# Will this change to a Trainium2 kernel pass its check?

The kernel runs 3 model parts in a row (gemma1b, dsv2, olmo1) on the 8 cores of one Trainium2 chip. It is written with Tile and Bass and kept as a source tree under src/, which a build step joins into one file. The check builds it, runs it in the instruction-level simulator with the race detector on, and compares the outputs with a reference. The source before the change passes.

## The change

~~~diff
--- a/src/dsv2/out.py
+++ b/src/dsv2/out.py
@@ -31,7 +31,7 @@
         t = mm(k, k.banks.acc(bank, 128, 1), sb["x2_sq"][:, m, _cols(g)], sb["ones"][:, 0:1], m == 0, m == 1, mark=m == 1)
     k.dve.wait(t)
     a = k.banks.free[bank] = copy(k.dve, sb["xg_src"].bitcast(F32)[:, g, 128:129], k.banks.acc(bank, 128, 1))
-    before = [k.m["y0b", 2], k.m["y0_rows", 2].read] if g else []
+    before = [k.m["y0b", 2]] if g else []
     k.m["xg", g] = k.exchange.gather(sb[f"xg{g}"].bitcast(I32)[:], sb["xg_src"].bitcast(I32)[:, g, :], "R p c -> S p R c", after=[a, k.m["xg_src", g], *before])
 def token_scales(k, g, bank):
     sb = k.sb
--- a/src/schedule.py
+++ b/src/schedule.py
@@ -69,7 +69,6 @@
     attend.softmax(k, (2, 3))
     qkv.values(k, 2)
     turn_x.own_x(k, 6)
-    inputs.load_down(k, 0, 2, k.pe.last)
     attend.turn_probs(k, 0, 4)
     attend.turn_probs(k, 1, 5)
     attend.mix(k, 7)
@@ -85,9 +84,9 @@
     act_tables.use(k, "gelu")
 def stream_for_dsv2(k):
     done = [k.m["x1", 2], k.m["y_attn"]]
-    d_inputs.load_tiles(k, "w_q", 4, 10, k.m["hT", 0])
-    inputs.load_down(k, 2, 7)
-    d_inputs.load_tiles(k, "w_q", 10, 16)
+    inputs.load_down(k, 0, 3, k.m["hT", 0])
+    inputs.load_down(k, 3, 7)
+    d_inputs.load_tiles(k, "w_q", 4, 16)
     d_inputs.load_tiles(k, "w_lift", 0, 4)
     d_inputs.load_tiles(k, "w_o", 0, 16)
     d_inputs.pad(k, done)
@@ -105,11 +104,12 @@
             fold.fold_tile(k, "wkv", i)
     for j in range(7):
         up(1, j)
-        if j > 1:
-            fold.fold_tile(k, "wq", 2 * j - 4), fold.fold_tile(k, "wq", min(2 * j - 3, 8))
-    gemma1b_down(k, 0, (4, 5, 6))
-    act_tables.use(k, "exp")
-    gemma1b_down(k, 1, (7, 4, 5))
+    act_tables.use(k, "exp")
+    for n, bank in enumerate((4, 5, 6, 7, 4, 5)):
+        mlp.down_part(k, n // 3, n % 3, bank, n % 3 == 1)
+        for i in {0: (0, 1), 1: (2, 3), 3: (4, 5), 4: (6, 7)}.get(n, ()):
+            fold.fold_tile(k, "wq", i)
+    fold.fold_tile(k, "wq", 8)
     fold.fold_lift(k)
     late(0), late(1), late(2)
     finish.start(k, 0, 7)
@@ -156,7 +156,6 @@
     project.latents(k, 1, 4)
     project.rotate_keys(k, 1, 3)
     queries(k, 1, (5, 6, 7))
-    finish.rows(k, 1, (0, 1))
     lift_half(k, 0, (4, 5, 2, 3))
     d_attend.scores(k, 0, 0, 6)
     d_attend.scores(k, 0, 1, 7)
@@ -178,7 +177,6 @@
     d_attend.turn_probs(k, 1, 1, 3)
     d_attend.mix(k, 1, 0, 6)
     d_attend.mix(k, 1, 1, 7)
-    finish.rows(k, 2, (0, 1))
     turn_keys(k, (2, 3), 1, 2, 3)
     d_out.w_o(k, 0, 4)
     d_out.residual(k, 0, 4)
@@ -190,15 +188,14 @@
     d_out.residual(k, 1, 5)
     turn_keys(k, (6, 7), 5)
     d_out.send(k, 1, 1)
-    turn_keys(k, (6, 7), 6, 7)
+    finish.rows(k, 1, (2, 3))
     o_project.prepare(k)
     d_mlp.zero_rows(k)
 def stream_for_olmo1(k):
     for i in range(3):
         for k0 in (0, 8):
             o_inputs.load_projection(k, i, k0, k0 + 8, ())
-    for part in (2, 3, 4):
-        o_inputs.load_values(k, part, k.m["keys read", part] if part < 4 else k.m["y0_rows", 2].read)
+    o_inputs.load_values(k, 2, k.m["keys read", 2])
 def dsv2_mlp_and_olmo1(k):
     up = lambda g, j: d_mlp.up_tile(k, g, j, UP[j % 2])
     def down(g, *quads, banks=(0, 1, 2, 3)):
@@ -211,13 +208,16 @@
     d_mlp.act(k, 0)
     up(1, 0)
     down(0, 0, 1, 2, 3, banks=(4, 5, 6, 7))
+    turn_keys(k, (4, 5), 6, 7)
+    o_inputs.load_values(k, 3, k.m["keys read", 3])
+    up(1, 1)
     turn_keys(k, (4, 5), 8, 9)
-    up(1, 1)
-    turn_keys(k, (4, 5), 10, 11)
     up(1, 2)
     d_mlp.finish(k, 0, 6)
     o_project.send(k)
+    finish.rows(k, 2, (4, 5))
     up(1, 3)
+    turn_keys(k, (6, 7), 10, 11)
     for part in (0, 1):
         o_inputs.load_values(k, part, k.m["keys read", part + 4])
     o_inputs.load_wo(k, k.m["y1b", 0])
@@ -233,6 +233,7 @@
         o_project.project(k, i, 5)
     o_project.token_scales(k, 4)
     down(1, 2, 3)
+    o_inputs.load_values(k, 4, k.m["y0_rows", 2].read)
     o_inputs.load_values(k, 5, k.m["d_y", 1].read)
     o_project.rotate(k, 4, 5)
     up(2, 1)
~~~

## Review

The change moves the load_down, finish.rows, turn_keys and load_values calls in src/schedule.py and drops one wait in src/dsv2/out.py. What does src/schedule.py hold around the first changed places, lines 1 to 80, before the change?

~~~text
$ cat -n src/schedule.py | sed -n '1,80p'
1	from src.common import act_tables, consts
2	from src.common.warm import warm
3	from src.dsv2 import attend as d_attend
4	from src.dsv2 import fold, lift, project, rows
5	from src.dsv2 import inputs as d_inputs
6	from src.dsv2 import mlp as d_mlp
7	from src.dsv2 import out as d_out
8	from src.gemma1b import attend, finish, inputs, mlp, out, qkv, tables, turn_x
9	from src.olmo1 import attend as o_attend
10	from src.olmo1 import inputs as o_inputs
11	from src.olmo1 import keys as o_keys
12	from src.olmo1 import out as o_out
13	from src.olmo1 import project as o_project
14	def gemma1b_attention(k):
15	    k.read_core_index()
16	    consts.load_first(k)
17	    inputs.load_x(k)
18	    inputs.load_small(k)
19	    act_tables.use(k, "exp")
20	    inputs.load_qkv(k, "w_k")
21	    inputs.load_tables(k)
22	    inputs.load_qkv(k, "w_q")
23	    inputs.load_qkv(k, "w_v")
24	    inputs.load_out(k)
25	    for k0 in (0, 3, 6):
26	        inputs.load_up(k, "w_gate", k0, k0 + 3)
27	    inputs.pad(k)
28	    k.exchange.prime()
29	    consts.load_second(k)
30	    d_inputs.load_small(k)
31	    warm(k, 12, 7)
32	    consts.first_gain(k)
33	    turn_x.turn_tile(k, 0)
34	    turn_x.turn_tile(k, 1)
35	    for kt in range(2, 9):
36	        turn_x.turn_tile(k, kt)
37	        qkv.keys(k, kt - 2)
38	        if kt in (3, 5):
39	            turn_x.token_squares(k, (3, 5).index(kt))
40	    turn_x.token_squares(k, 2)
41	    qkv.keys(k, 7)
42	    qkv.keys(k, 8)
43	    turn_x.token_scales(k)
44	    tables.spread_gains(k, 1)
45	    tables.build(k, "k", 1)
46	    qkv.project(k, "q", 0)
47	    qkv.rotate(k, "k", 0, 0)
48	    qkv.project(k, "q", 1)
49	    qkv.rotate(k, "k", 1, 1)
50	    qkv.turn_rotated(k, "k", 0, 0)
51	    tables.build(k, "q", 1)
52	    qkv.project(k, "v", 0)
53	    qkv.rotate(k, "k", 2, 0)
54	    qkv.turn_rotated(k, "k", 1, 1)
55	    qkv.rotate(k, "q", 0, 1)
56	    qkv.values(k, 0)
57	    qkv.project(k, "v", 1)
58	    inputs.load_up(k, "w_up", 0, 3, k.pe.last)
59	    inputs.load_up(k, "w_up", 3, 6)
60	    qkv.turn_rotated(k, "k", 2, 0)
61	    qkv.rotate(k, "q", 1, 0)
62	    qkv.turn_rotated(k, "q", 0, 1)
63	    qkv.values(k, 1)
64	    qkv.project(k, "v", 2)
65	    inputs.load_up(k, "w_up", 6, 9, k.pe.last)
66	    attend.scores(k, 0, 2)
67	    qkv.turn_rotated(k, "q", 1, 0)
68	    attend.scores(k, 1, 3)
69	    attend.softmax(k, (2, 3))
70	    qkv.values(k, 2)
71	    turn_x.own_x(k, 6)
72	    inputs.load_down(k, 0, 2, k.pe.last)
73	    attend.turn_probs(k, 0, 4)
74	    attend.turn_probs(k, 1, 5)
75	    attend.mix(k, 7)
76	def gemma1b_out(k):
77	    consts.turn_gains(k, 6)
78	    fold.turn_tables(k, 7)
79	    warm(k, 8, 5)
80	    d_inputs.load_kv(k, [k.m["mix"], k.m["kr", "q", 1], k.m["xo"]])
~~~

Line 72 of src/schedule.py is the early load_down that the change deletes. What do lines 160 to 239 of src/schedule.py show of finish.rows, turn_keys and load_values before the change?

~~~text
$ cat -n src/schedule.py | sed -n '160,239p'
160	    lift_half(k, 0, (4, 5, 2, 3))
161	    d_attend.scores(k, 0, 0, 6)
162	    d_attend.scores(k, 0, 1, 7)
163	    d_attend.softmax(k, 0, (6, 7))
164	    lift_half(k, 1, (4, 5, 0, 1))
165	    for chunk, free in ((0, k.m["query", 1, 1]), (1, k.m["query", 1, 1]), (2, [k.m["kn", 1, 1], k.m["d_v", 1]])):
166	        o_inputs.load_keys(k, chunk, free)
167	    d_attend.turn_probs(k, 0, 0, 2)
168	    d_attend.turn_probs(k, 0, 1, 3)
169	    d_attend.mix(k, 0, 0, 6)
170	    d_attend.mix(k, 0, 1, 7)
171	    d_attend.scores(k, 1, 0, 4)
172	    d_attend.scores(k, 1, 1, 5)
173	    d_attend.softmax(k, 1, (4, 5))
174	    turn_keys(k, (0, 1), 0)
175	    finish.start(k, 2, 0)
176	    finish.end(k, 2, 1)
177	    d_attend.turn_probs(k, 1, 0, 2)
178	    d_attend.turn_probs(k, 1, 1, 3)
179	    d_attend.mix(k, 1, 0, 6)
180	    d_attend.mix(k, 1, 1, 7)
181	    finish.rows(k, 2, (0, 1))
182	    turn_keys(k, (2, 3), 1, 2, 3)
183	    d_out.w_o(k, 0, 4)
184	    d_out.residual(k, 0, 4)
185	    turn_keys(k, (6, 7), 4)
186	    d_out.send(k, 0, 0)
187	    d_out.w_o(k, 1, 5)
188	    for chunk in (3, 4, 5):
189	        o_inputs.load_keys(k, chunk, k.m["d_out", 1] if chunk == 3 else k.m["keys read", chunk - 4])
190	    d_out.residual(k, 1, 5)
191	    turn_keys(k, (6, 7), 5)
192	    d_out.send(k, 1, 1)
193	    turn_keys(k, (6, 7), 6, 7)
194	    o_project.prepare(k)
195	    d_mlp.zero_rows(k)
196	def stream_for_olmo1(k):
197	    for i in range(3):
198	        for k0 in (0, 8):
199	            o_inputs.load_projection(k, i, k0, k0 + 8, ())
200	    for part in (2, 3, 4):
201	        o_inputs.load_values(k, part, k.m["keys read", part] if part < 4 else k.m["y0_rows", 2].read)
202	def dsv2_mlp_and_olmo1(k):
203	    up = lambda g, j: d_mlp.up_tile(k, g, j, UP[j % 2])
204	    def down(g, *quads, banks=(0, 1, 2, 3)):
205	        for n in quads:
206	            d_mlp.down(k, g, n // 2, n % 2, banks[n], n % 2 == 1)
207	    d_out.token_scales(k, 0, 5)
208	    act_tables.use(k, "silu")
209	    for j in range(6):
210	        up(0, j)
211	    d_mlp.act(k, 0)
212	    up(1, 0)
213	    down(0, 0, 1, 2, 3, banks=(4, 5, 6, 7))
214	    turn_keys(k, (4, 5), 8, 9)
215	    up(1, 1)
216	    turn_keys(k, (4, 5), 10, 11)
217	    up(1, 2)
218	    d_mlp.finish(k, 0, 6)
219	    o_project.send(k)
220	    up(1, 3)
221	    for part in (0, 1):
222	        o_inputs.load_values(k, part, k.m["keys read", part + 4])
223	    o_inputs.load_wo(k, k.m["y1b", 0])
224	    up(1, 4)
225	    up(1, 5)
226	    d_mlp.act(k, 1)
227	    act_tables.use(k, "exp")
228	    o_project.center(k, 4)
229	    d_out.token_scales(k, 1, 5)
230	    up(2, 0)
231	    down(1, 0, 1)
232	    for i in range(3):
233	        o_project.project(k, i, 5)
234	    o_project.token_scales(k, 4)
235	    down(1, 2, 3)
236	    o_inputs.load_values(k, 5, k.m["d_y", 1].read)
237	    o_project.rotate(k, 4, 5)
238	    up(2, 1)
239	    o_attend.scores(k, 0, 96, 4)
~~~

Lines 160 to 239 of src/schedule.py showed finish.rows 2, turn_keys and load_values at their old places. What do finish.start, finish.end, finish.send and finish.rows read, write and wait for in src/gemma1b/finish.py?

~~~text
$ cat -n src/gemma1b/finish.py | sed -n '1,80p'
1	from src.common.kit import ALU, F32, I32
2	from src.common.norms import squares, token_scale
3	from src.common.ops import act_copy, tt, turn
4	from src.gemma1b.config import EACH, KT
5	from src.gemma1b.mlp import total
6	from src.gemma1b.out import norm_end, norm_start, own
7	def start(k, g, bank):
8	    y, ready = total(k, g, bank)
9	    k.banks.free[bank] = norm_start(k, g, y, ready, k.g["g_m2"])
10	def y0_of(k, g):
11	    return k.sb[f"yr_src{g}"][:, 0:9, :]
12	def end(k, g, bank):
13	    sb, y = k.sb, y0_of(k, g)
14	    a = norm_end(k, g, bank)
15	    k.dve.wait(a)
16	    k.m["y0b", g] = k.m["norm free", g % 2] = tt(k.dve, y, sb[f"yg{g % 2}"][:], sb["x1"][:, :, own(g)], ALU.add)
17	    if g < 2:
18	        k.m["y0 sq", g] = squares(k, y, k.m["y0b", g], sb[f"nsq{g % 2}"][:])
19	def send(k, g, bank):
20	    sb, src = k.sb, k.sb[f"yr_src{g}"]
21	    ones = [sb["twos"][:] if kt < 7 else sb["ones"][:] for kt in range(KT)]
22	    ready = [k.m["y0 sq", g], k.m["twos"]]
23	    scale = src.bitcast(F32)[:].rearrange("p a b -> p (a b)")[:, 72:88]
24	    a = k.m["norm free", g % 2] = token_scale(k, sb[f"nsq{g % 2}"][:], ready, scale, 2048, bank, ones)
25	    k.m["yr", g] = k.exchange.gather(sb[f"yr{g}"].bitcast(I32)[:].rearrange("p r a b -> p r (a b)"), src.bitcast(I32)[:].rearrange("p a b -> p (a b)"),
26	                                      "R p f -> S p R f", after=[a, k.m["y0b", g]])
27	def rows(k, g, banks):
28	    sb, done, before = k.sb, [], k.m.get("y0 read")
29	    k.pe.wait(k.m["y0b", g])
30	    for b, k0, k1 in ((banks[0], 0, 5), (banks[1], 5, 9)):
31	        k.pe.wait(k.banks.free[b])
32	        for kt in range(k0, k1):
33	            t = turn(k, k.banks.turn(b, EACH, 128, 128 * (kt - k0)), y0_of(k, g)[:, kt, :], k.c["ident"], mark=kt == k1 - 1)
34	        k.act.wait(t, before)
35	        e = k.banks.free[b] = act_copy(k, sb["y0_tok"][:, 128 * k0 : 128 * k1], k.banks.turn(b, EACH, 128 * (k1 - k0)))
36	        done.append(e)
37	    k.m["y0_rows", g] = k.exchange.gather(k.out_rows[g][:, :, :], sb["y0_tok"][:], "R p f -> S R p f", after=done)
38	    k.m["y0 read"] = k.m["y0_rows", g].read
~~~

Lines 160 to 239 of src/schedule.py did not show the exchange or the memory behind the calls. Which lines of src/ define or use the marks y0b, y0_rows, folded, keys read and hT?

~~~text
$ grep -rnE 'y0b|y0_rows|"folded"|keys read|"hT"|kT free|xg_src|"xg"|xg\{' src
src/olmo1/keys.py:8:    k.m["keys read", chunk] = t
src/olmo1/keys.py:12:    lane.wait(t, k.m["kT free"])
src/main.py:22:    k.out_rows = [nc.dram_tensor(f"y0_rows{g}", [8, 16, 1152], BF, addr_space="Shared") for g in range(3)]
src/gemma1b/mlp.py:7:        pe.wait(k.m["hT", g], k.m[w], k.m["pad"], k.banks.free[bank])
src/gemma1b/mlp.py:20:        k.pe.wait(k.m["hT", g], k.banks.free[bank])
src/gemma1b/finish.py:16:    k.m["y0b", g] = k.m["norm free", g % 2] = tt(k.dve, y, sb[f"yg{g % 2}"][:], sb["x1"][:, :, own(g)], ALU.add)
src/gemma1b/finish.py:18:        k.m["y0 sq", g] = squares(k, y, k.m["y0b", g], sb[f"nsq{g % 2}"][:])
src/gemma1b/finish.py:26:                                      "R p f -> S p R f", after=[a, k.m["y0b", g]])
src/gemma1b/finish.py:29:    k.pe.wait(k.m["y0b", g])
src/gemma1b/finish.py:37:    k.m["y0_rows", g] = k.exchange.gather(k.out_rows[g][:, :, :], sb["y0_tok"][:], "R p f -> S R p f", after=done)
src/gemma1b/finish.py:38:    k.m["y0 read"] = k.m["y0_rows", g].read
src/gemma1b/out.py:43:    k.m["hT", g] = k.exchange.gather(sb[f"hT{g}"][:], sb[f"h_src{g}"][:], "R p k t -> S p R k t", after=[a])
src/schedule.py:88:    d_inputs.load_tiles(k, "w_q", 4, 10, k.m["hT", 0])
src/schedule.py:148:    d_inputs.load_down(k, k.m["folded"])
src/schedule.py:149:    k.m["kT free"] = k.m["up done", 2]
src/schedule.py:189:        o_inputs.load_keys(k, chunk, k.m["d_out", 1] if chunk == 3 else k.m["keys read", chunk - 4])
src/schedule.py:201:        o_inputs.load_values(k, part, k.m["keys read", part] if part < 4 else k.m["y0_rows", 2].read)
src/schedule.py:222:        o_inputs.load_values(k, part, k.m["keys read", part + 4])
src/schedule.py:256:    for name, arrival in (("y0_rows0", k.m["y0_rows", 0]), ("y0_rows1", k.m["y0_rows", 1]), ("y0_rows2", k.m["y0_rows", 2]), ("y1_all0", k.m["y1_rows", 0])):
src/dsv2/mlp.py:6:    k.pe.wait(k.m["d_pad"], k.m[w], k.m["xg", h], k.banks.free[bank])
src/dsv2/mlp.py:8:        t = mm(k, k.banks.acc(bank, 128, n), k.sb[w][:, FF * kt + h0 : FF * kt + h0 + 128], k.sb[f"xg{h}"][:, kt // 2, 128 * (kt % 2) + c0 : 128 * (kt % 2) + c0 + n],
src/dsv2/plan.py:22:    row("D", 27136, ("xg0", [128, 8, 258], BF), ("xg_src", [128, 2, 258], BF))
src/dsv2/fold.py:13:    dve.wait(k.m.get(f"d_{what}_raw"), k.m.get(("loaded", f"d_{what}_raw")), k.m["gains"], k.m.get("folded"))
src/dsv2/fold.py:22:    k.m["folded"] = k.m[f"d_{what}"] = a
src/dsv2/fold.py:42:    k.m["folded"] = t
src/dsv2/attend.py:32:        k.m["d_mix", g] = k.exchange.gather(sb[f"d_mix{g}"][:], sb["d_mix_src"][:], "R p h t -> S p R h t", after=[e, k.m["y0b", 2] if g else None])
src/dsv2/out.py:24:    e = tt(dve, sb["xg_src"][:, g, 0:256].rearrange("p (m t) -> p m t", m=2), sb["x2"][:, :, _cols(g)], over_tokens(k.g["d_m"], 128), ALU.mult)
src/dsv2/out.py:25:    k.m["xg_src", g] = e
src/dsv2/out.py:33:    a = k.banks.free[bank] = copy(k.dve, sb["xg_src"].bitcast(F32)[:, g, 128:129], k.banks.acc(bank, 128, 1))
src/dsv2/out.py:34:    before = [k.m["y0b", 2], k.m["y0_rows", 2].read] if g else []
src/dsv2/out.py:35:    k.m["xg", g] = k.exchange.gather(sb[f"xg{g}"].bitcast(I32)[:], sb["xg_src"].bitcast(I32)[:, g, :], "R p c -> S p R c", after=[a, k.m["xg_src", g], *before])
src/dsv2/out.py:39:    k.dve.wait(k.m["xg", g])
src/dsv2/out.py:40:    parts = sb[f"xg{g}"].bitcast(F32)[:, :, 128:129].rearrange("p r c -> p c r")
~~~

The grep of marks left the places of the tiles other than xg0 and xg_src unread. On which lines of src/ are y0_tok, yr_src2, xg1, the w_down tiles, o_v parts and the plan rows named or placed?

~~~text
$ grep -rnE 'y0_tok|yr_src|w_down|down\{|xg1|row\(|o_v|values' src
src/olmo1/inputs.py:9:def load_values(k, part, after):
src/olmo1/inputs.py:11:    out = k.sb["o_v0"][:, CHUNK * part : CHUNK * part + CHUNK, :] if part < 4 else k.sb[f"o_v{part - 3}"][:]
src/olmo1/inputs.py:12:    k.m.setdefault("o_v", []).append(k.stream.load(out, k.ins["olmo1_v_past"][b : b + CHUNK, h, :, :].rearrange("b s e -> s b e"), after))
src/olmo1/project.py:39:    k.m["o_vT"] = k.banks.free[qkv_bank] = tt(dve, sb["o_vT"][:].rearrange("p (h b) -> p h b", h=2), qkv[:, 4:6, :], over_tiles(sb["o_scale"][:], 2), ALU.mult)
src/olmo1/plan.py:4:    row("B", 0, ("o_kT", [128, 96, 128], BF), ("o_w", [128, 16, 768], BF))
src/olmo1/plan.py:5:    row("B", 24576 + 8192, ("y2_all", [48, 8, 256], BF))
src/olmo1/plan.py:6:    row("C", 0, ("o_keys", [128, 4, 16, 128], BF))
src/olmo1/plan.py:7:    at = row("C", 0, ("o_v0", [128, 64, 128], BF), ("y1T", [128, 8, 2, 48], BF), ("o_c", [128, 16, 48], BF), ("o_sq", [128, 16, 48], BF),
src/olmo1/plan.py:10:    row("D", 36864, ("o_v1", [128, 16, 128], BF))
src/olmo1/plan.py:11:    at = row("D", 46272, ("o_v2", [128, 16, 128], BF), ("o_wo", [128, 16, 256], BF))
src/olmo1/plan.py:13:    at = row("D", 40960, ("o_e", [96, 128], F32), ("o_p", [96, 128], BF), ("o_pT", [128, 96], BF), ("o_qk", [128, 4, 48], BF),
src/olmo1/plan.py:14:             ("o_vT", [128, 96], F32), ("o_q", [128, 96], BF), ("o_qxk", [128, 96], F32))
src/olmo1/plan.py:16:    row("D", 25600, ("o_cg", [128, 16, 48], BF))
src/olmo1/plan.py:17:    row("D", 31232, ("o_s", [128, 96], F32))
src/olmo1/attend.py:46:    k.dve.wait(t, k.m["o_vT"], k.m["o_qxk"])
src/olmo1/attend.py:47:    k.m["o_new v"] = k.banks.free[new_bank] = tt(k.dve, sb["o_qxk"][:], sb["o_vT"][:], w, ALU.mult)
src/olmo1/attend.py:50:    k.pe.wait(k.m["o_pT"], k.m["o_v"], k.banks.free[bank] if first == 0 else None)
src/olmo1/attend.py:52:        v = sb["o_v0"][:, pair, :] if pair < 64 else sb[f"o_v{pair // 16 - 3}"][:, pair % 16, :]
src/main.py:10:        "gemma1b_w_q": (None, HEADS), "gemma1b_w_gate": (None, ALL), "gemma1b_w_up": (None, ALL), "gemma1b_w_down": (ALL, None),
src/main.py:12:        "dsv2_w_gate": (None, ALL), "dsv2_w_up": (None, ALL), "dsv2_w_down": (ALL, None),
src/main.py:30:    nc.sync.dma_start(out=outs[1][0:128, :], in_=row("y1_all0"))
src/main.py:31:    nc.sync.dma_start(out=outs[2][:, :], in_=row("y2_all"))
src/main.py:32:    nc.sync.dma_start(out=outs[1][128:256, :], in_=row("y1_all1"))
src/gemma1b/inputs.py:27:    down, n, full = k.ins["gemma1b_w_down"], HIDDEN[-1][1], min(k1, 6)
src/gemma1b/inputs.py:29:        k.m.setdefault("w_down", []).append(k.stream.load(k.sb["w_down"][:, k0:full, :], tiles(down, k0, full), after))
src/gemma1b/inputs.py:31:        k.m.setdefault("w_down", []).append(k.stream.load(k.sb["w_down"][0:n, 6, :], down[768:864, :], after))
src/gemma1b/mlp.py:42:    pe.wait(k.m["w_down"], k.banks.free[bank])
src/gemma1b/mlp.py:46:            t = mm(k, k.banks.acc(bank, 128, 128, 128 * (m - 3 * c)), sb["w_down"][0:size, j, 128 * m : 128 * m + 128], sb[f"hid{g}"][0:size, j, :],
src/gemma1b/plan.py:6:    row("A", 0, ("x_tok", [128, 3, 1152], BF), ("xT", [128, 9, 384], BF), ("w_k", [128, 9, 256], BF), ("w_v", [128, 9, 256], BF),
src/gemma1b/plan.py:8:    row("B", 0, ("w_gate", [128, KT * FF + PAD], BF), ("w_up", [128, KT * FF + PAD], BF), ("w_down", [128, 7, 1152], BF))
src/gemma1b/plan.py:9:    row("C", 22656, ("junk", [128, 3, 1152], BF), ("x48", [48, 1152], BF))
src/gemma1b/plan.py:10:    at = row("D", 0, ("mask", [128, 2, 384], BF), ("cos", [128, 3, 128], BF), ("sin", [128, 3, 128], BF), ("head_gains", [1, 512], BF),
src/gemma1b/plan.py:15:    at = row("D", at, ("mix_src", [128, 8, 2, 24], BF), ("mix", [128, 8, 2, 24], BF), ("cos_q", [128, 2, 128], BF), ("sin_q", [128, 2, 128], BF))
src/gemma1b/plan.py:17:    at = row("D", 32768, ("xo", [128, KT, OWN], BF), ("x1", [128, KT, OWN], F32))
src/gemma1b/plan.py:19:        at = row("D", at, (f"nsq{slot}", [128, KT, EACH], BF), (f"yg{slot}", [128, KT, EACH], F32), (f"x1g{slot}", [128, KT, EACH], F32))
src/gemma1b/plan.py:21:        at = row("D", at, (f"h_src{g}", [128, KT, EACH], BF), (f"yr_src{g}", [128, KT + 2, EACH], BF))
src/gemma1b/plan.py:22:    at = row("D", at, ("y0_tok", [16, 1152], BF))
src/gemma1b/plan.py:25:        row("D", BLOCK * g, (f"hT{g}", [128, 8, KT, EACH], BF), (f"hid{g}", [128, 7, 128], BF), (f"y_src{g}", [128, 8, KT, EACH], BF),
src/gemma1b/plan.py:27:    row("D", BLOCK * 2 + 2304 + 1792, ("gate2", [128, 7, 128], BF))
src/gemma1b/plan.py:28:    row("D", BLOCK * GROUPS, ("act1", [128, 2, 128], BF))
(76 lines in all)
~~~

The grep of marks did not list the files of the tree. Which files does src/ hold, so that the exchange, banks and lane code can be found?

~~~text
$ wc -l src/*
    1 src/NAME
  206 src/build.py
    3 src/common/act_tables.py
   37 src/common/arena.py
   10 src/common/banks.py
   71 src/common/consts.py
   28 src/common/exchange.py
   17 src/common/finished.py
   34 src/common/kit.py
   29 src/common/lanes.py
   23 src/common/norms.py
   28 src/common/ops.py
   23 src/common/softmax.py
   16 src/common/stream.py
    7 src/common/warm.py
   32 src/dsv2/attend.py
    9 src/dsv2/config.py
   42 src/dsv2/fold.py
   31 src/dsv2/inputs.py
   37 src/dsv2/lift.py
   56 src/dsv2/mlp.py
   47 src/dsv2/out.py
   29 src/dsv2/plan.py
   53 src/dsv2/project.py
    9 src/dsv2/rows.py
   39 src/gemma1b/attend.py
    9 src/gemma1b/config.py
   38 src/gemma1b/finish.py
   48 src/gemma1b/inputs.py
   61 src/gemma1b/mlp.py
   43 src/gemma1b/out.py
   28 src/gemma1b/plan.py
   57 src/gemma1b/qkv.py
   18 src/gemma1b/tables.py
   45 src/gemma1b/turn_x.py
   32 src/main.py
   57 src/olmo1/attend.py
    3 src/olmo1/config.py
   14 src/olmo1/inputs.py
   14 src/olmo1/keys.py
   19 src/olmo1/out.py
   17 src/olmo1/plan.py
   46 src/olmo1/project.py
  272 src/schedule.py
 1738 total
~~~

The lines 17 to 22 of src/gemma1b/plan.py stack xo, x1 and y0_tok from 32768. How do lines 1 to 28 of src/gemma1b/plan.py size each tile in row D?

~~~text
$ cat -n src/gemma1b/plan.py | sed -n '1,28p'
1	from src.common.kit import BF, F32
2	from src.gemma1b.config import EACH, FF, GROUPS, KT, OWN, PAD
3	BLOCK = 8704
4	def place(k):
5	    row = k.sb.row
6	    row("A", 0, ("x_tok", [128, 3, 1152], BF), ("xT", [128, 9, 384], BF), ("w_k", [128, 9, 256], BF), ("w_v", [128, 9, 256], BF),
7	        ("w_q", [128, 9, 256], BF), ("w_o", [128, 8, 1152], BF))
8	    row("B", 0, ("w_gate", [128, KT * FF + PAD], BF), ("w_up", [128, KT * FF + PAD], BF), ("w_down", [128, 7, 1152], BF))
9	    row("C", 22656, ("junk", [128, 3, 1152], BF), ("x48", [48, 1152], BF))
10	    at = row("D", 0, ("mask", [128, 2, 384], BF), ("cos", [128, 3, 128], BF), ("sin", [128, 3, 128], BF), ("head_gains", [1, 512], BF),
11	             ("ck", [128, 3, 256], F32), ("sk", [128, 3, 256], F32), ("cq", [128, 2, 256], F32), ("sq", [128, 2, 256], F32),
12	             ("kT", [128, 2, 384], BF), ("qT", [128, 2, 192], BF), ("v", [128, 3, 256], BF), ("t1", [128, 2, 256], F32),
13	             ("t2", [128, 2, 256], F32), ("kr", [128, 2, 256], BF), ("prob", [128, 2, 384], F32), ("probn", [128, 2, 384], BF),
14	             ("probT", [128, 3, 192], BF))
15	    at = row("D", at, ("mix_src", [128, 8, 2, 24], BF), ("mix", [128, 8, 2, 24], BF), ("cos_q", [128, 2, 128], BF), ("sin_q", [128, 2, 128], BF))
16	    assert at <= 32768
17	    at = row("D", 32768, ("xo", [128, KT, OWN], BF), ("x1", [128, KT, OWN], F32))
18	    for slot in (0, 1):
19	        at = row("D", at, (f"nsq{slot}", [128, KT, EACH], BF), (f"yg{slot}", [128, KT, EACH], F32), (f"x1g{slot}", [128, KT, EACH], F32))
20	    for g in range(GROUPS):
21	        at = row("D", at, (f"h_src{g}", [128, KT, EACH], BF), (f"yr_src{g}", [128, KT + 2, EACH], BF))
22	    at = row("D", at, ("y0_tok", [16, 1152], BF))
23	    assert at <= 43712
24	    for g in range(GROUPS):
25	        row("D", BLOCK * g, (f"hT{g}", [128, 8, KT, EACH], BF), (f"hid{g}", [128, 7, 128], BF), (f"y_src{g}", [128, 8, KT, EACH], BF),
26	            (f"y_dst{g}", [128, 8, KT, EACH], BF))
27	    row("D", BLOCK * 2 + 2304 + 1792, ("gate2", [128, 7, 128], BF))
28	    row("D", BLOCK * GROUPS, ("act1", [128, 2, 128], BF))
~~~

The hits for o_v0, o_v1 and o_v2 show rows in src/olmo1/plan.py beside o_keys, but lines were cut from the list. Which tiles do lines 1 to 17 of src/olmo1/plan.py place at which offsets?

~~~text
$ cat -n src/olmo1/plan.py | sed -n '1,17p'
1	from src.common.kit import BF, F32
2	def place(k):
3	    row = k.sb.row
4	    row("B", 0, ("o_kT", [128, 96, 128], BF), ("o_w", [128, 16, 768], BF))
5	    row("B", 24576 + 8192, ("y2_all", [48, 8, 256], BF))
6	    row("C", 0, ("o_keys", [128, 4, 16, 128], BF))
7	    at = row("C", 0, ("o_v0", [128, 64, 128], BF), ("y1T", [128, 8, 2, 48], BF), ("o_c", [128, 16, 48], BF), ("o_sq", [128, 16, 48], BF),
8	             ("o_mix", [128, 8, 2, 48], BF))
9	    assert at <= 22656
10	    row("D", 36864, ("o_v1", [128, 16, 128], BF))
11	    at = row("D", 46272, ("o_v2", [128, 16, 128], BF), ("o_wo", [128, 16, 256], BF))
12	    assert at == 58560
13	    at = row("D", 40960, ("o_e", [96, 128], F32), ("o_p", [96, 128], BF), ("o_pT", [128, 96], BF), ("o_qk", [128, 4, 48], BF),
14	             ("o_vT", [128, 96], F32), ("o_q", [128, 96], BF), ("o_qxk", [128, 96], F32))
15	    assert at <= 43712
16	    row("D", 25600, ("o_cg", [128, 16, 48], BF))
17	    row("D", 31232, ("o_s", [128, 96], F32))
~~~

The file list showed src/common/exchange.py with 28 lines, which decides what a gather waits for and what .read means. How does the exchange order gathers and reads in those lines?

~~~text
$ cat -n src/common/exchange.py | sed -n '1,28p'
1	from concourse import mybir
2	from src.common.lanes import Mark
3	F32 = mybir.dt.float32
4	class Exchange:
5	    def __init__(self, k):
6	        self.k, self.sends = k, 0
7	        self.all_read = []
8	    def _send(self, after, out, in_, **word):
9	        pool = self.k.pool
10	        pool.wait(after)
11	        n, self.sends = self.sends, self.sends + 1
12	        arrived, read = self.k.tc.alloc_semaphore(f"arrived{n}"), self.k.tc.alloc_semaphore(f"read{n}")
13	        trigger = pool.eng.remote_dma_broadcast_einops(out, in_, remote_sem=arrived, local_sem=read, **word)
14	        mark = Mark(arrived, trigger.ins.remote_sem_inc())
15	        mark.read = Mark(read, pool.eng.remote_dma_broadcast_local_sem_inc)
16	        mark.ready = after
17	        self.all_read.append(mark.read)
18	        return mark
19	    def prime(self):
20	        sb = self.k.sb
21	        if "prime_src" not in sb.tensors:
22	            self.k.m["prime_src"] = self.k.pool.done(self.k.nc.gpsimd.memset(sb.tiny("prime_src", [128, 2], F32)[:], 0.0))
23	        landing = sb.tiny(f"prime{self.sends}", [128, 8, 2], F32)
24	        self.all_read.append(self.gather(landing[:], sb["prime_src"][:], "R p c -> S p R c", after=[self.k.m["prime_src"]]))
25	    def gather(self, out, in_, word, after=()):
26	        return self._send(after, out, in_, repeat=word)
27	    def scatter(self, out, in_, word, after=()):
28	        return self._send(after, out, in_, rearrange=word)
~~~

In row D the tiles from 32768 end with y0_tok near 40160, so o_v1 at 36864 and the o_e to o_qxk row at 40960 may share its bytes. Which lines of src/olmo1/project.py write tiles of that row, and what do they wait for?

~~~text
$ cat -n src/olmo1/project.py | sed -n '1,46p'
1	from src.common.kit import ALU, BF, F32
2	from src.common.norms import column_sums, over_tiles, over_tokens, squares
3	from src.common.ops import copy, mm, rsqrt, stt, ts, tt
4	def prepare(k):
5	    sb, dve = k.sb, k.dve
6	    temp = sb.tiny("o_rot_t", [128, 128], F32)
7	    dve.wait(k.m["consts"], k.m["gains"])
8	    a = ts(dve, temp[:], k.c["ident"], k.g["cos"], ALU.mult)
9	    dve.wait(a)
10	    k.m["o_rot"] = stt(dve, sb.tiny("o_rot", [128, 128], BF)[:], k.c["swap128"], k.g["sin"], temp[:], ALU.mult, ALU.add)
11	    k.m["ones_f"] = k.pool.done(k.nc.gpsimd.memset(sb.tiny("ones_f", [128, 1], F32)[:], 1.0))
12	def send(k):
13	    k.m["y1T"] = k.exchange.gather(k.sb["y1T"][:], k.sb["y1b"][:, :, 0:48], "R p m t -> S p R m t", after=[k.m["y1b", 0]])
14	def center(k, bank):
15	    sb, y = k.sb, k.sb["y1T"][:].rearrange("p r m t -> p (r m) t")
16	    mean, t = column_sums(k, bank, [y[:, j, :] for j in range(16)], sb["over2048"][:], [k.m["y1T"], k.m["over2048"]])
17	    k.dve.wait(k.m["y1T"], t)
18	    k.m["o_c"] = k.banks.free[bank] = tt(k.dve, sb["o_c"][:], y, over_tiles(mean, 16), ALU.subtract)
19	    k.dve.wait(k.m["o_c"])
20	    k.m["o_cg"] = tt(k.dve, sb["o_cg"][:], sb["o_c"][:], over_tokens(k.g["o_a"], 48), ALU.mult)
21	    k.m["o_sq"] = squares(k, sb["o_c"][:], k.m["o_c"], sb["o_sq"][:])
22	def project(k, i, bank):
23	    out = k.banks.acc(bank, 128, 288).rearrange("p (t b) -> p t b", t=6)
24	    k.pe.wait(k.m["o_cg"], k.m["o_w", i], k.banks.free[bank] if i == 0 else None)
25	    for part in (2 * i, 2 * i + 1):
26	        for j in range(16):
27	            k.m["o_qkv"] = mm(k, out[:, part, :], k.sb["o_w"][:, j, 128 * part : 128 * part + 128], k.sb["o_cg"][:, j, :], j == 0, j == 15, mark=j == 15)
28	def token_scales(k, bank):
29	    sb = k.sb
30	    scale = sb.tiny("o_scale", [128, 48], F32)
31	    var, t = column_sums(k, bank, [sb["o_sq"][:, j, :] for j in range(16)], sb["over2048"][:], [k.m["o_sq"]])
32	    k.act.wait(t)
33	    k.m["o_scale"] = k.banks.free[bank] = rsqrt(k, scale[:], scale[:], var, 1.0, sb["eps"][:])
34	def rotate(k, bank, qkv_bank):
35	    sb, dve = k.sb, k.dve
36	    qkv = k.banks.acc(qkv_bank, 128, 288).rearrange("p (t b) -> p t b", t=6)
37	    dve.wait(k.m["o_qkv"], k.m["o_scale"])
38	    a = tt(dve, sb["o_qk"][:], qkv[:, 0:4, :], over_tiles(sb["o_scale"][:], 4), ALU.mult)
39	    k.m["o_vT"] = k.banks.free[qkv_bank] = tt(dve, sb["o_vT"][:].rearrange("p (h b) -> p h b", h=2), qkv[:, 4:6, :], over_tiles(sb["o_scale"][:], 2), ALU.mult)
40	    k.pe.wait(a, k.m["o_rot"], k.banks.free[bank])
41	    rot = k.banks.acc(bank, 128, 192)
42	    t = mm(k, rot, sb["o_rot"][:], sb["o_qk"][:].rearrange("p a b -> p (a b)"), True, True, mark=True)
43	    dve.wait(t)
44	    k.m["o_q"] = copy(dve, sb["o_q"][:], rot[:, 0:96])
45	    dve.wait(k.m["o_q"])
46	    k.m["o_qxk"] = k.banks.free[bank] = tt(dve, sb["o_qxk"][:], sb["o_q"][:], rot[:, 96:192], ALU.mult)
~~~

The sizes in the gemma1b plan depend on constants that no printed line has set. What do the config files define for OWN, EACH, GROUPS, FF and PAD?

~~~text
$ grep -rnE '^(OWN|EACH|GROUPS|FF|PAD|KT|HIDDEN|YT|CHUNK|[A-Z, ]+) ?=|free =|def (acc|turn|act_copy|copy)\b' src
src/olmo1/config.py:1:BATCH, D, PAIRS = 48, 2048, 96
src/olmo1/config.py:2:SCALE = 0.088388348
src/olmo1/config.py:3:CHUNK, PLACES = 16, 4
src/main.py:6:ALL = ("core_a", "core_b", "hbm")
src/main.py:7:HEADS = ("core_a", "core_b")
src/gemma1b/config.py:1:TOKENS, D, HEAD, FF = 384, 1152, 256, 864
src/gemma1b/config.py:2:KT = 9
src/gemma1b/config.py:3:OWN = 48
src/gemma1b/config.py:4:EPS = 1e-6
src/gemma1b/config.py:5:SCALE = 0.0625
src/gemma1b/config.py:6:WINDOW = 256
src/gemma1b/config.py:7:HIDDEN = [(128 * j, min(128, FF - 128 * j)) for j in range(7)]
src/gemma1b/config.py:8:PAD = 128 * 7 - FF
src/gemma1b/config.py:9:GROUPS, EACH = 3, 16
src/gemma1b/turn_x.py:5:SHARE = (0, 2, 4, 5, 7)
src/gemma1b/plan.py:3:BLOCK = 8704
src/gemma1b/attend.py:4:ROWS = (128, 64)
src/gemma1b/qkv.py:5:BANK = {("k", 0): 2, ("k", 1): 3, ("k", 2): 4, ("q", 0): 5, ("q", 1): 6, ("v", 0): 7, ("v", 1): 0, ("v", 2): 1}
src/schedule.py:95:UP = ((0, 2), (1, 3))
src/common/act_tables.py:1:SETS = {"exp": "natural_log_exp_and_others", "gelu": "gelu_apprx_tanh_and_others", "silu": "silu_and_others"}
src/common/kit.py:8:BF = mybir.dt.bfloat16
src/common/kit.py:11:ALU = mybir.AluOpType
src/common/kit.py:12:ACT = mybir.ActivationFunctionType
src/common/kit.py:13:X = mybir.AxisListType.X
src/common/arena.py:2:BASE = 16512
src/common/arena.py:3:ZONES = {"CONST": (0, 8192), "A": (8192, 46080), "B": (54272, 49152), "C": (103424, 47232), "D": (150656, 62176)}
src/common/arena.py:4:SIZE = {mybir.dt.bfloat16: 2, mybir.dt.float32: 4}
src/common/banks.py:6:        self.free = [None] * 8
src/common/banks.py:7:    def acc(self, b, n, cols, first=0):
src/common/banks.py:9:    def turn(self, b, n, cols, first=0):
src/common/consts.py:6:NEVER = -(2.0**100)
src/common/consts.py:7:GAINS = [("g_a2", "gemma1b_g_a2", 9), ("g_m", "gemma1b_g_m", 9), ("g_m2", "gemma1b_g_m2", 9), ("d_a", "dsv2_g_a", 16), ("d_c", "dsv2_g_c", 4), ("d_m", "dsv2_g_m", 2), ("o_a", "olmo1_g_a", 16)]
src/common/ops.py:5:def turn(k, out, in_, ident, mark=False):
src/common/ops.py:11:def act_copy(k, out, in_, scale=1.0):
src/common/ops.py:25:def copy(lane, out, a):
src/dsv2/config.py:1:TOKENS, D, FF = 256, 2048, 684
src/dsv2/config.py:2:YT = 9
src/dsv2/config.py:3:SCALE = 0.093819419
src/dsv2/config.py:4:HIDDEN = [(128 * j, min(128, FF - 128 * j)) for j in range(6)]
src/dsv2/config.py:5:PAD = 128 * 6 - FF
(47 lines in all)
~~~

Whether DVE's write of o_qk is ordered after the read of the y0_rows 2 gather decides the o_qk hazard. Which lines of src/ use a read mark, y0 read, all_read, or write o_qk and o_vT?

~~~text
$ grep -rnE '\.read\b|y0 read|all_read|o_qk\b|o_vT|\.ready\b' src
src/olmo1/project.py:38:    a = tt(dve, sb["o_qk"][:], qkv[:, 0:4, :], over_tiles(sb["o_scale"][:], 4), ALU.mult)
src/olmo1/project.py:39:    k.m["o_vT"] = k.banks.free[qkv_bank] = tt(dve, sb["o_vT"][:].rearrange("p (h b) -> p h b", h=2), qkv[:, 4:6, :], over_tiles(sb["o_scale"][:], 2), ALU.mult)
src/olmo1/project.py:42:    t = mm(k, rot, sb["o_rot"][:], sb["o_qk"][:].rearrange("p a b -> p (a b)"), True, True, mark=True)
src/olmo1/plan.py:13:    at = row("D", 40960, ("o_e", [96, 128], F32), ("o_p", [96, 128], BF), ("o_pT", [128, 96], BF), ("o_qk", [128, 4, 48], BF),
src/olmo1/plan.py:14:             ("o_vT", [128, 96], F32), ("o_q", [128, 96], BF), ("o_qxk", [128, 96], F32))
src/olmo1/attend.py:46:    k.dve.wait(t, k.m["o_vT"], k.m["o_qxk"])
src/olmo1/attend.py:47:    k.m["o_new v"] = k.banks.free[new_bank] = tt(k.dve, sb["o_qxk"][:], sb["o_vT"][:], w, ALU.mult)
src/gemma1b/finish.py:28:    sb, done, before = k.sb, [], k.m.get("y0 read")
src/gemma1b/finish.py:38:    k.m["y0 read"] = k.m["y0_rows", g].read
src/schedule.py:201:        o_inputs.load_values(k, part, k.m["keys read", part] if part < 4 else k.m["y0_rows", 2].read)
src/schedule.py:236:    o_inputs.load_values(k, 5, k.m["d_y", 1].read)
src/schedule.py:271:    k.pool.wait(k.exchange.all_read)
src/common/exchange.py:7:        self.all_read = []
src/common/exchange.py:15:        mark.read = Mark(read, pool.eng.remote_dma_broadcast_local_sem_inc)
src/common/exchange.py:16:        mark.ready = after
src/common/exchange.py:17:        self.all_read.append(mark.read)
src/common/exchange.py:24:        self.all_read.append(self.gather(landing[:], sb["prime_src"][:], "R p c -> S p R c", after=[self.k.m["prime_src"]]))
src/dsv2/attend.py:13:    k.act.wait(k.m["y", 2].read if g else None)
src/dsv2/attend.py:29:    k.act.wait(t, k.m["d_mix", 0].read if g else None)
src/dsv2/out.py:34:    before = [k.m["y0b", 2], k.m["y0_rows", 2].read] if g else []
~~~

The grep over src/ lists the waits on read marks; y0_rows 2 read is awaited at schedule.py 201 and out.py 34, and at the end through all_read. y0_tok spans 40160 to 42464; o_qk starts at 40960+512+256+192 = 41920. Does the check report an unordered access to y0_tok?

## Verdict

1. The change delays finish.rows 1 and 2, the load of w_down tiles 0 and 1, wq folds and turn_keys of halves 6 to 11, puts the loads of w_down tiles 2 to 6 ahead of w_q 4 to 10, and removes the y0_rows 2 read wait at out.py 34.
2. Weights: the PE still waits on the w_down list (mlp.py 42); fold_tile waits on the loaded marks of its own raw tile (fold.py 13); fold 8 stays last, so folded still covers d_down. No hazard found.
3. Keys: values 3 follows halves 6 and 7 and waits on keys read 3; parts 0 and 1 follow halves 8 to 11. Closed.
4. finish.rows waits for the previous read of y0_tok (finish.py 28, 34). Closed.
5. The heaviest risk is y0_tok, D 40160 to 42464, source of the y0_rows 2 gather. o_qk is D 41920 to 42304 (olmo1/plan.py 13). Before, Pool waited for that read before sending xg 1, and DVE waited on xg 1 (out.py 39) before rotate.
6. Now xg 1 is sent before finish.rows 2. rotate (project.py 37) waits on o_qkv and o_scale; y1T precedes the gather on Pool. The read is awaited before load_values 4, whose mark o_v reaches PE only in mix (attend.py 50), after rotate. In the lines read, nothing orders DVE's o_qk write after the gather's read: likely a data race.

Forecast: data race.

## The check

~~~text
tile_stack_gemma1b_dsv2_olmo1.py: 42 modules, 1576 lines
E   concourse.bass_interp.WorkerRaceCondition: Worker process crashed during simulation: 1 (exit code 1), 2 (exit code 1), 3 (exit code 1), 4 (exit code 1), 5 (exit code 1), 6 (exit code 1), 7 (exit code 1), 8 (exit code 1)
E   Worker 1 raised bass_rust.RaceCondition: Single-core race (core 0)
E   WRITE(timed_kernel/o_qk_231) without proper synchronization with prior op READ(timed_kernel/y0_tok_140) that updates read20 to 16, but this WRITE only waited on read20 >= 0. The prior op reads the source of core 0's remote-DMA group 20: 7 of 8 directions arrived; core 0 semaphore 168: arrival value 4, this WRITE is ordered after 0; core 3 semaphore 168: arrival value 12, this WRITE is ordered after 0; core 5 semaphore 168: arrival value 12, this WRITE is ordered after 0; core 4 semaphore 168: arrival value 12, this WRITE is ordered after 0; core 2 semaphore 168: arrival value 12, this WRITE is ordered after 0; core 1 semaphore 168: arrival value 12, this WRITE is ordered after 0; core 7 semaphore 168: arrival value 16, this WRITE is ordered after 0 (semaphore values counted in increments since the start of the program).
E   Prior Instruction I-3095 :  PL RemoteDMABroadcastHostgenTriggerAnt wait:S[lane_act]>=124 out=[dt.bfloat16@y0_rows2_set:[[1, 1], [1, 147456]]] in=[dt.bfloat16@timed_kernel/y0_tok_140_set:[[1152, 16], [1, 1152]]] contiguous_bytes=2304 remote_sem=168 remote_sem_name=arrived20 local_sem_update=SyncUpdate(sync_type='semaphore', id=169, ant_name='read20', update_mode='sem-add-imm', update_value=16, update_reg=None) src_stride_d=0 src_stride_i=262144 src_stride_j=0 dst_stride_s=36864 dst_stride_i=2304 dst_stride_j=0 dim_i=16 dim_j=1 dst_shared=True cce=0 cce_dtype=0 replica_group_size=8 port_peer_only=False  layer=timed_kernel
E   Current Instruction I-3560 : DVE TensorTensor wait:S[lane_act]>=133 out=[dt.bfloat16@timed_kernel/o_qk_231_set:[[192, 128], [1, 192]]] in=[dt.float32@bank5_set:[[512, 128], [1, 192]], dt.float32@timed_kernel/o_scale_3476_set:[[48, 128], [0, 4], [1, 48]]] op=AluOpType.mult  update:S[lane_dve]++1 layer=timed_kernel
E   Prior READ AP: PhysicalAccessPattern(ap=[[1152, 16], [1, 1152]], offset=0, dtype=dt.bfloat16, dynamic_ap_info=None, memref='timed_kernel/y0_tok_140', memsetref='timed_kernel/y0_tok_140_set', shape_register=None, bass_ap=None)
E   Current WRITE AP: PhysicalAccessPattern(ap=[[192, 128], [1, 192]], offset=0, dtype=dt.bfloat16, dynamic_ap_info=None, memref='timed_kernel/o_qk_231', memsetref='timed_kernel/o_qk_231_set', shape_register=None, bass_ap=None)
E   Shadow view of prior READ:1135
E   Shadow view of current WRITE:2097
E   Prior Instruction Traceback:
E     File "test_sim_stack_gemma1b_dsv2_olmo1.py", line 1161, in test_tile_stack_gemma1b_dsv2_olmo1
E       _rtest()
E     File "test_sim_stack_gemma1b_dsv2_olmo1.py", line 867, in test_tile_stack_gemma1b_dsv2_olmo1
E       _ret = tile_stack_gemma1b_dsv2_olmo1_kernel(tc, ins, outs)
E     File "src/main.py:25, in tile_stack_gemma1b_dsv2_olmo1_kernel
E       schedule__run(k)
E     File "src/schedule.py:269, in schedule__run
E       schedule__dsv2_mlp_and_olmo1(k)
E     File "src/schedule.py:218, in schedule__dsv2_mlp_and_olmo1
E       gemma1b_finish__rows(k, 2, (4, 5))
E     File "src/gemma1b/finish.py:37, in gemma1b_finish__rows
E       k.m["y0_rows", g] = k.exchange.gather(k.out_rows[g][:, :, :], sb["y0_tok"][:], "R p f -> S R p f", after=done)
E     File "src/common/exchange.py:26, in gather
E       return self._send(after, out, in_, repeat=word)
E     File "src/common/exchange.py:13, in _send
E       trigger = pool.eng.remote_dma_broadcast_einops(out, in_, remote_sem=arrived, local_sem=read, **word)
E     File "concourse/bass.py", line 830, in remote_dma_broadcast_einops
E   Current Instruction Traceback:
E     File "test_sim_stack_gemma1b_dsv2_olmo1.py", line 1161, in test_tile_stack_gemma1b_dsv2_olmo1
E       _rtest()
E     File "test_sim_stack_gemma1b_dsv2_olmo1.py", line 867, in test_tile_stack_gemma1b_dsv2_olmo1
E       _ret = tile_stack_gemma1b_dsv2_olmo1_kernel(tc, ins, outs)
E     File "src/main.py:25, in tile_stack_gemma1b_dsv2_olmo1_kernel
E       schedule__run(k)
E     File "src/schedule.py:269, in schedule__run
E       schedule__dsv2_mlp_and_olmo1(k)
E     File "src/schedule.py:238, in schedule__dsv2_mlp_and_olmo1
E       olmo1_project__rotate(k, 4, 5)
E     File "src/olmo1/project.py:38, in olmo1_project__rotate
...
E     File "src/common/ops.py:14, in common_ops__tt
E       return lane.done(lane.eng.tensor_tensor(out=out, in0=a, in1=b, op=op))
E   caused by RuntimeError: in instruction I-3560: OpDebugInfo(OpDebugInfoData { op_name: None, tensorizer_id: None, filename: Some("tile_stack_gemma1b_dsv2_olmo1.py"), lineno: Some(292), bass_funcname: Some("common_ops__tt"), kernel_name: Some("test_tile_stack_gemma1b_dsv2_olmo1:timed_kernel"), 
E   (The other workers' errors are in this exception's `raised`, and on stderr.)
1 failed
~~~

## Finding the cause

The check confirmed an unordered pair: the gather's read of y0_tok and DVE's write of o_qk, with read20 awaited at 0 only. No other race is named in the printed output. Does a DVE wait on the y0_rows 2 read mark in rotate, before o_qk and o_vT are written, clear the pair?

The message names DVE's write of o_qk (project.py 38, from rotate at schedule.py 238) and the prior read of y0_tok by the y0_rows 2 gather (finish.py 37, from schedule.py 218). y0_tok holds D 40160 to 42464 and o_qk D 41920 to 42304, so they share bytes. The gather raises read20 to 16, but the write is ordered only after read20 at 0. The change set this off at out.py 34, where it dropped the y0_rows 2 read mark from the waits of xg 1: DVE awaited xg 1 at out.py 39, ahead of rotate. With finish.rows 2 moved behind that send, the old place cannot hold the wait. SP is shown awaiting the read (load_values 4), and so is Pool at the end, through all_read; rotate follows neither wait.

~~~diff
--- a/src/olmo1/project.py
+++ b/src/olmo1/project.py
@@ -34,7 +34,7 @@
 def rotate(k, bank, qkv_bank):
     sb, dve = k.sb, k.dve
     qkv = k.banks.acc(qkv_bank, 128, 288).rearrange("p (t b) -> p t b", t=6)
-    dve.wait(k.m["o_qkv"], k.m["o_scale"])
+    dve.wait(k.m["o_qkv"], k.m["o_scale"], k.m["y0_rows", 2].read)
     a = tt(dve, sb["o_qk"][:], qkv[:, 0:4, :], over_tiles(sb["o_scale"][:], 4), ALU.mult)
     k.m["o_vT"] = k.banks.free[qkv_bank] = tt(dve, sb["o_vT"][:].rearrange("p (h b) -> p h b", h=2), qkv[:, 4:6, :], over_tiles(sb["o_scale"][:], 2), ALU.mult)
     k.pe.wait(a, k.m["o_rot"], k.banks.free[bank])
~~~

The check should pass. DVE waits for read20 at 16 before o_qk and o_vT; o_e and o_p, which also lie on y0_tok, are written after DVE results that follow rotate. The gather is triggered on Pool without needing rotate, so no cycle of waits is expected.

~~~text
tile_stack_gemma1b_dsv2_olmo1.py: 42 modules, 1576 lines
Relative error of output 0 in the simulator: 4.993e-03
Relative error of output 1 in the simulator: 6.618e-03
Relative error of output 2 in the simulator: 7.546e-03
1 passed
~~~

## Why

In zone D, `y0_tok`, the source of the `y0_rows` 2 gather (`src/gemma1b/finish.py` line 37), shares bytes with `o_qk`, which DVE writes in `rotate` (`src/olmo1/project.py` line 38). The change dropped the gather's read mark from the waits before the `xg` 1 send in `src/dsv2/out.py` and moved `finish.rows` 2 behind that send. The race detector then reported RaceCondition: the write was ordered only after `read20` at 0, while the gather's read raises it to 16. Adding that read mark to the wait in `rotate`, with the rest of the change kept, passed. The runs do not separate the dropped wait from the move.

Before the change and in the version that passed, DVE's write of `o_qk` came after a wait for the gather's read of `y0_tok`, first through `xg` 1, then directly; the version with neither raced.

Read before the verdict: src/schedule.py:1-80, src/schedule.py:160-239, src/gemma1b/finish.py:1-80, src/gemma1b/plan.py:1-28, src/olmo1/plan.py:1-17, src/common/exchange.py:1-28, src/olmo1/project.py:1-46.
